# Will this change to a Trainium2 kernel pass its check?

The kernel runs 3 model parts in a row (bertb, ebf, cerebras) on the 8 cores of one Trainium2 chip. It is written with Tile and Bass and kept as a source tree under src/, which a build step joins into one file. The check builds it, runs it in the instruction-level simulator with the race detector on, and compares the outputs with a reference. The source before the change passes.

## The change

~~~diff
--- a/src/bertb/attend.py
+++ b/src/bertb/attend.py
@@ -1,3 +1,4 @@
+from src.bertb import project
 from src.bertb.config import SEG0, T
 from src.bertb.project import windows
 from src.common.types import ACT, ALU, AX
@@ -10,6 +11,8 @@
     return [(q0 + u, min(128, nq - u)) for u in range(0, nq, 128)]
 def unit0(c):
     return sum(len(units(i)) for i in range(c))
+def mix_bank(c):
+    return 7 - c % 2
 def score(k, c, u, half):
     nc, att = k.nc, k.s.att
     head, (q, m) = CHUNKS[c][0], units(c)[u]
@@ -34,14 +37,14 @@
     nc, att = k.nc, k.s.att
     m, g = units(c)[u][1], unit0(c) + u
     nc.tensor.wait_ge(att["nm"], g + 1)
-    if u == 0:
-        nc.tensor.wait_ge(att["rc"], c)
-    row = k.arena.bank(6, 1, m, 128 * u, row0=64)
+    if u == 0 and c >= 2:
+        nc.tensor.wait_ge(att["mv"], c - 1)
+    row = k.arena.bank(mix_bank(c), 1, m, 128 * u, row0=64)
     nc.tensor.matmul(row, k.t["nm"][0:m, g % 4 : g % 4 + 1], k.t["ident"][0:m, 0:m], start=True, stop=True).then_inc(att["rw"], 1)
 def row_copy(k, c):
     head, q0, nq = CHUNKS[c]
     k.nc.scalar.wait_ge(k.s.att["rw"], unit0(c + 1))
-    k.nc.scalar.copy(k.t[f"q{head}"][64:65, q0 : q0 + nq], k.arena.bank(6, 1, nq, row0=64)).then_inc(k.s.att["rc"], 1)
+    k.nc.scalar.copy(k.t[f"q{head}"][64:65, q0 : q0 + nq], k.arena.bank(mix_bank(c), 1, nq, row0=64)).then_inc(k.s.att["rc"], 1)
 def turned(k, c, i):
     nc, att = k.nc, k.s.att
     head, q0, nq = CHUNKS[c]
@@ -65,10 +68,8 @@
     head, _, nq = CHUNKS[c]
     e = N_KEY * c + i
     nc.tensor.wait_ge(att["ex"], e + 1)
-    if i == 0:
-        nc.tensor.wait_ge(att["mv"], c)
     nc.tensor.matmul(
-        k.arena.bank(7, 128, nq), k.t["vab"][:, i, "ab".index(head), :], k.t["pt"][:, e % RING, 0:nq], start=i == 0, stop=i == N_KEY - 1
+        k.arena.bank(mix_bank(c), 128, nq), k.t["vab"][:, i, "ab".index(head), :], k.t["pt"][:, e % RING, 0:nq], start=i == 0, stop=i == N_KEY - 1
     ).then_inc(att["av"], 1)
 def inverse(k, n, c):
     nc, s, att, t = k.nc, k.s, k.s.att, k.t
@@ -76,13 +77,13 @@
     nc.scalar.wait_ge(att["av"], N_KEY * (c + 1))
     if c:
         nc.scalar.wait_ge(att["mv"], c)
-    nc.scalar.activation(out=t["rinv"][:, 0:nq], in_=k.arena.bank(7, 64, nq, row0=64), func=ACT.Ln).then_inc(s.act, 1)
+    nc.scalar.activation(out=t["rinv"][:, 0:nq], in_=k.arena.bank(mix_bank(c), 64, nq, row0=64), func=ACT.Ln).then_inc(s.act, 1)
     nc.scalar.wait_ge(s.act, n.act + 2 * c + 1)
     nc.scalar.activation(out=t["rinv"][:, 0:nq], in_=t["rinv"][:, 0:nq], func=ACT.Exp, scale=-1.0).then_inc(s.act, 1)
 def mix(k, n, c):
     nc, s, att, t = k.nc, k.s, k.s.att, k.t
     head, q0, nq = CHUNKS[c]
-    num, rinv = k.arena.bank(7, 64, nq), t["rinv"][:, 0:nq]
+    num, rinv = k.arena.bank(mix_bank(c), 64, nq), t["rinv"][:, 0:nq]
     nc.vector.wait_ge(s.act, n.act + 2 * c + 2)
     if head == "a":
         nc.vector.tensor_tensor(t["mixa"][:, q0 : q0 + nq], num, rinv, ALU.mult).then_inc(att["mv"], 1)
@@ -100,11 +101,15 @@
             by = lambda ap: ap.rearrange("p (g r q) -> p g r q", g=3, r=8)
         op = nc.vector.tensor_tensor(out, by(num), by(t["kept"][:, half, 0:nq]), ALU.mult)
     op.then_inc(att["mv"], 1)
-def items(c):
-    out = [(score, c, u, half) for u in range(len(units(c))) for half in range(2)]
-    for u in range(len(units(c))):
-        out.insert(min(len(out), 2 * u + 4 + u), (turn, c, u))
-    return out
+def ahead(c, i):
+    u = len(units(c))
+    if i < 8:
+        return [(score, c, j // 2, j % 2) for j in range(2 * u) if 8 * j // (2 * u) == i]
+    return [(turn, c, j) for j in range(u) if (j == u - 1) == (i == 9)]
+def run(k, item):
+    item[0](k, *item[1:])
+    if item[0] is score and item[3] == 1:
+        negate(k, *item[1:3])
 def emit(k, n):
     nc, s = k.nc, k.s
     nc.tensor.wait_ge(s.act, n.act)
@@ -114,29 +119,33 @@
     nc.scalar.wait_ge(s.pe, n.pe)
     nc.vector.wait_ge(s.pe, n.pe)
     nc.vector.memset(k.t["mixa"][:, T:], 0.0)
-    def run(item):
-        f, c, u = item[0], item[1], item[2]
-        f(k, *item[1:])
-        if f is score and item[3] == 1:
-            negate(k, c, u)
-    for item in items(0):
-        run(item)
+    for u in range(2):
+        run(k, (score, 0, u, 0))
+        run(k, (score, 0, u, 1))
+        project.values(k, n, u)
+    turn(k, 0, 0)
+    turn(k, 0, 1)
     row_copy(k, 0)
+    project.values(k, n, 2)
+    nc.tensor.wait_ge(s.act, n.act + 3)
+    n = n._replace(pe=n.pe + 3, act=n.act + 3)
     for c in range(len(CHUNKS)):
-        ahead = items(c + 1) if c + 1 < len(CHUNKS) else []
         turned(k, c, 0)
         turned(k, c, 1)
         for i in range(N_KEY):
             exponential(k, c, i)
-            for item in ahead[len(ahead) * i // 9 : len(ahead) * (i + 1) // 9] if i < 9 else []:
-                run(item)
+            if i == 1 and c:
+                inverse(k, n, c - 1)
+                mix(k, n, c - 1)
+            for item in ahead(c + 1, i) if c + 1 < len(CHUNKS) else ():
+                run(k, item)
             product(k, c, i)
             if i + 2 < N_KEY:
                 turned(k, c, i + 2)
-            if i == N_KEY - 2 and ahead:
-                row_copy(k, c + 1)
-        inverse(k, n, c)
-        mix(k, n, c)
+        if c + 1 < len(CHUNKS):
+            row_copy(k, c + 1)
+    inverse(k, n, c)
+    mix(k, n, c)
     return n._replace(act=n.act + 2 * len(CHUNKS), dve=n.dve + 4)
 def windows_of_a(k, n):
     nc, s, t = k.nc, k.s, k.t
--- a/src/bertb/load.py
+++ b/src/bertb/load.py
@@ -3,10 +3,11 @@
 from src.bertb.plan import B_DOWN, B_O
 def first_act(k):
     nc, s, rows = k.nc, k.s, k.t["rows0"]
-    for i, name in enumerate(("bertb_w_q", "bertb_w_k", "bertb_w_v")):
-        nc.scalar.dma_start(out=k.t["wraw"][:, i], in_=k.ins[name][:, :].rearrange("(k p) n -> p k n", p=128)).then_inc(s.first["wqkv"], 16)
-    for i, name in enumerate(("bertb_b_q", "bertb_b_k", "bertb_b_v")):
-        nc.scalar.dma_start(out=rows[0:1, 192 * i : 192 * i + 192], in_=bass.AP(k.ins[name], 0, [[192, 1], [1, 192]])).then_inc(s.first["row"], 16)
+    for i, name in enumerate("kqv"):
+        w = k.ins[f"bertb_w_{name}"][:, :].rearrange("(k p) n -> p k n", p=128)
+        nc.scalar.dma_start(out=k.t["wkqv"][:, i], in_=w).then_inc(s.first[f"w{name}"], 16)
+        b = bass.AP(k.ins[f"bertb_b_{name}"], 0, [[192, 1], [1, 192]])
+        nc.scalar.dma_start(out=rows[0:1, 192 * i : 192 * i + 192], in_=b).then_inc(s.first["row"], 16)
 def first_sync(k):
     nc, s = k.nc, k.s
     tiles = k.ins["bertb_x"][:, :].rearrange("(t p) d -> p t d", p=128)
--- a/src/bertb/plan.py
+++ b/src/bertb/plan.py
@@ -8,8 +8,7 @@
     first = [
         ("xs", [128, 10, D], BF16, 0),
         ("xT", [128, 6, PAD], BF16, 15360),
-        ("wraw", [128, 3, 6, 192], BF16, 30816),
-        ("wab", [128, 3, 6, 128], BF16, 37728),
+        ("wkqv", [128, 3, 6, 192], BF16, 30816),
         ("ka", [128, T], BF16, 42336),
         ("kb", [128, T], BF16, 44896),
         ("qa", [128, T], BF16, 47456),
@@ -17,7 +16,7 @@
         ("qb", [128, 8 * HALF], BF16, 52608),
         ("vab", [128, 10, 2, 128], BF16, 54080),
         ("recv", [128, 8, LOC], BF16, 59200),
-        ("rows0", [1, 2496], BF16, 62144),
+        ("rows0", [1, 2112], BF16, 62144),
         ("own", [120, 2, D], BF16, 67136),
         ("gm_bm", [120, 2, D], BF16, 70208),
         ("pm", [128, 8], F32, 73280),
@@ -38,9 +37,9 @@
         ("tmp", [120, 2, D], F32, 29472),
     ]
     return A.table(arena, A.WORK, A.END, first + over_xs + ffn)
-PE_PROJECT, PE_VEC, PE_OUT, PE_NORM, PE_UP, PE_DOWN, PE_END = 0, 19, 22, 24, 28, 52, 57
+PE_PROJECT, PE_VEC, PE_ATTEND, PE_OUT, PE_NORM, PE_UP, PE_DOWN, PE_END = 0, 16, 19, 22, 24, 28, 52, 57
 ATT = {"sc": 32, "mx": 32, "nm": 16, "rw": 16, "rc": 5, "st": 50, "ex": 50, "av": 50, "mv": 5}
-RAW, AB, B_O, B_DOWN = 0, 576, 960, 1728
+B_KQV, B_O, B_DOWN = 0, 576, 1344
 def units(ins):
     wo, up, down = ins["bertb_w_o"], ins["bertb_w_up"], ins["bertb_w_down"]
     lo, hi = slice(0, 64), slice(64, 128)
--- a/src/bertb/project.py
+++ b/src/bertb/project.py
@@ -1,9 +1,10 @@
 from concourse import bass
 from src.bertb.config import HEAD, SEG0, T
-from src.bertb.plan import AB, RAW
+from src.bertb.plan import B_KQV
+from src.common.mm import accumulate
 from src.common.types import ACT, ALU
 CHUNKS = ((0, 512), (512, 512), (1024, 256))
-SELECT = 12
+SELECT = 8
 def frames(k, n):
     nc, s, t = k.nc, k.s, k.t
     nc.gpsimd.wait_ge(s.pool, n.pool)
@@ -17,23 +18,16 @@
         nc.gpsimd.memset(t[name][64:65, :], 1.0).then_inc(s.pool, 1)
     return n._replace(pool=n.pool + 8)
 def select(k, n):
-    nc, s, t = k.nc, k.s, k.t
-    h, not_h = 0, 1
-    raw = t["rows0"][0:1, RAW:AB].rearrange("p (i c) -> p i c", i=3)
-    ab = t["rows0"][0:1, AB : AB + 384].rearrange("p (i c) -> p i c", i=3)
-    par = t["par"]
-    pairs = [(t["wab"][:, i], t["wraw"][:, i], 128) for i in range(3)] + [(ab, raw, 1)]
+    nc, s, par = k.nc, k.s, k.t["par"]
+    rows = k.t["rows0"][0:1, B_KQV : B_KQV + 576].rearrange("p (i c) -> p i c", i=3)
+    nc.vector.wait_ge(s.first["row"], 48)
     nc.vector.wait_ge(s.dve, n.dve)
-    nc.vector.wait_ge(s.first["wqkv"], 48)
-    nc.vector.wait_ge(s.first["row"], 48)
-    for out, src, p in pairs:
-        nc.vector.tensor_scalar(out[:, :, 0:64], src[:, :, 0:64], par[0:p, not_h : not_h + 1], None, ALU.mult).then_inc(s.dve, 1)
-    for out, src, p in pairs:
-        nc.vector.tensor_copy(out[:, :, 64:128], src[:, :, 64:128]).then_inc(s.dve, 1)
-    for i, (out, src, p) in enumerate(pairs):
-        nc.vector.wait_ge(s.dve, n.dve + 1 + i)
-        nc.vector.scalar_tensor_tensor(out[:, :, 0:64], src[:, :, 128:192], par[0:p, h : h + 1], out[:, :, 0:64], ALU.mult, ALU.add).then_inc(s.dve, 1)
-    return n._replace(dve=n.dve + SELECT)
+    for i, (w, p) in enumerate([(rows, 1)] + [(k.t["wkqv"][:, i], 128) for i in range(3)]):
+        if i:
+            nc.vector.wait_ge(s.first["w" + "kqv"[i - 1]], 16)
+        nc.vector.tensor_scalar(w[:, :, 0:64], w[:, :, 0:64], par[0:p, 1:2], None, ALU.mult).then_inc(s.dve, 1)
+        nc.vector.wait_ge(s.dve, n.dve + 2 * i + 1)
+        nc.vector.scalar_tensor_tensor(w[:, :, 0:64], w[:, :, 128:192], par[0:p, 0:1], w[:, :, 0:64], ALU.mult, ALU.add).then_inc(s.dve, 1)
 def transposes(k, n, lo, hi):
     nc, s, t = k.nc, k.s, k.t
     for i in range(lo, hi):
@@ -46,60 +40,36 @@
         op.then_inc(s.pe, 1)
         src = k.arena.bank16(bank, 128, 768).rearrange("p (c q) -> p c q", c=6)
         dst = t["xT"][:, :, 128 * i : 128 * i + 128]
+        pe = n.pe + i + 2 * (i // 4) + 1
         if i % 2:
-            nc.scalar.wait_ge(s.pe, n.pe + groups_before(i) + 1)
+            nc.scalar.wait_ge(s.pe, pe)
             nc.scalar.copy(dst, src).then_inc(s.act, 1)
         else:
-            nc.vector.wait_ge(s.pe, n.pe + groups_before(i) + 1)
+            nc.vector.wait_ge(s.pe, pe)
             nc.vector.tensor_copy(dst, src).then_inc(s.dve, 1)
-def groups_before(i):
-    return i + 3 * (i // 4)
 def evacs(i):
-    return i // 2 + 1 + 3 * (i // 4) + (SELECT if i % 2 == 0 and i >= 4 else 0)
+    return i // 2 + 1 + 2 * (i // 4) + (SELECT if i % 2 == 0 and i >= 4 else 0)
 def chunk(k, n, c):
     nc, s, t = k.nc, k.s, k.t
     lo, size = CHUNKS[c]
-    tiles = size // 128
     done = min(4 * c + 4, 10)
-    for j in range(3):
-        g = 3 * c + j
-        bank = 4 + g % 4
-        pe = n.pe + done + g + 1
-        before = n._replace(act=n.act + done // 2 + g, dve=n.dve + SELECT + done // 2 + g)
+    for j in range(2):
+        g = 2 * c + j
+        if c == 0:
+            nc.tensor.wait_ge(s.dve, n.dve + 2 + 4 + 2 * j)
         if j == 0:
-            nc.tensor.wait_ge(s.act, before.act)
-            nc.tensor.wait_ge(s.dve, before.dve)
-        elif g >= 4:
-            was = n.act + min(4 * ((g - 4) // 3) + 4, 10) // 2 + g - 3
-            nc.tensor.wait_ge(s.act, was)
-            nc.tensor.wait_ge(s.dve, was - n.act + n.dve + SELECT)
-        if j < 2:
-            w = 1 - j
-            ps = k.arena.bank(bank, 128, size)
-            for c6 in range(6):
-                nc.tensor.matmul(ps, t["wab"][:, w, c6, :], t["xT"][:, c6, lo : lo + size], start=c6 == 0, stop=False)
-            nc.tensor.matmul(ps, t["rows0"][0:1, AB + 128 * w : AB + 128 * w + 128], t["ones"][0:1, 0:size], start=False, stop=True).then_inc(s.pe, 1)
-        else:
-            for i in range(tiles):
-                ps = k.arena.bank(bank, 128, 128, 128 * i)
-                for c6 in range(6):
-                    nc.tensor.matmul(ps, t["xT"][:, c6, lo + 128 * i : lo + 128 * i + 128], t["wab"][:, 2, c6, :], start=c6 == 0, stop=False)
-                op = nc.tensor.matmul(ps, t["ones"][0:1, 0:128], t["rows0"][0:1, AB + 256 : AB + 384], start=False, stop=True)
-            op.then_inc(s.pe, 1)
-        nc.vector.wait_ge(s.pe, pe)
-        nc.scalar.wait_ge(s.pe, pe)
-        a, b = k.arena.bank(bank, 64, size), k.arena.bank(bank, 64, size, row0=64)
-        if j == 0:
-            nc.vector.tensor_copy(t["ka"][0:64, lo : lo + size], a).then_inc(s.dve, 1)
-            nc.scalar.copy(t["kb"][0:64, lo : lo + size], b).then_inc(s.act, 1)
-        elif j == 1:
-            nc.vector.tensor_scalar(t["qa"][0:64, lo : lo + size], a, 0.125, None, ALU.mult).then_inc(s.dve, 1)
-            nc.scalar.activation(out=t["qbn"][:, lo : lo + size], in_=b, func=ACT.Copy, scale=0.125).then_inc(s.act, 1)
-        else:
-            v = k.arena.bank(bank, 128, 128 * tiles).rearrange("p (i h c) -> p i h c", i=tiles, h=2)
-            out = t["vab"][:, 4 * c : 4 * c + tiles, :, 0:HEAD]
-            nc.vector.tensor_copy(out[0:64], v[0:64]).then_inc(s.dve, 1)
-            nc.scalar.copy(out[64:128], v[64:128]).then_inc(s.act, 1)
+            nc.tensor.wait_ge(s.act, n.act + done // 2 + g)
+            nc.tensor.wait_ge(s.dve, n.dve + done // 2 + g + (SELECT if c else 0))
+        ps = k.arena.bank(4 + g % 4, 128, size)
+        accumulate(nc, ps, [(t["wkqv"][:, j, i, 0:128], t["xT"][:, i, lo : lo + size]) for i in range(6)], stop=False)
+        bias = t["rows0"][0:1, B_KQV + 192 * j : B_KQV + 192 * j + 128]
+        accumulate(nc, ps, [(bias, t["ones"][0:1, 0:size])], start=False).then_inc(s.pe, 1)
+        nc.vector.wait_ge(s.pe, n.pe + done + g + 1)
+        nc.scalar.wait_ge(s.pe, n.pe + done + g + 1)
+        a, b = (t["ka"], t["kb"]) if j == 0 else (t["qa"], t["qbn"])
+        scale = 0.125 if j else 1.0
+        nc.vector.tensor_scalar(a[0:64, lo : lo + size], ps[0:64], scale, None, ALU.mult).then_inc(s.dve, 1)
+        nc.scalar.activation(out=b[0:64, lo : lo + size], in_=ps[64:128], func=ACT.Copy, scale=scale).then_inc(s.act, 1)
 def emit(k, n):
     k.nc.tensor.wait_ge(k.s.pool, 4)
     for c in range(3):
@@ -107,7 +77,21 @@
         if c == 0:
             select(k, n._replace(dve=n.dve + 2))
         chunk(k, n, c)
-    return n._replace(pe=n.pe + 19, act=n.act + 14, dve=n.dve + 14 + SELECT)
+    return n._replace(pe=n.pe + 16, act=n.act + 11, dve=n.dve + 11 + SELECT)
+def values(k, n, c):
+    nc, s, t = k.nc, k.s, k.t
+    lo, size = CHUNKS[c]
+    tiles = size // 128
+    if c == 2:
+        nc.tensor.wait_ge(s.act, n.act + 1)
+    for i in range(tiles):
+        ps = k.arena.bank(4 + c % 2, 128, 128, 128 * i)
+        accumulate(nc, ps, [(t["xT"][:, j, lo + 128 * i : lo + 128 * i + 128], t["wkqv"][:, 2, j, 0:128]) for j in range(6)], stop=False)
+        op = accumulate(nc, ps, [(t["ones"][0:1, 0:128], t["rows0"][0:1, B_KQV + 384 : B_KQV + 512])], start=False)
+    op.then_inc(s.pe, 1)
+    nc.scalar.wait_ge(s.pe, n.pe + c + 1)
+    v = k.arena.bank(4 + c % 2, 128, size).rearrange("p (i h c) -> p i h c", i=tiles, h=2)
+    nc.scalar.copy(t["vab"][:, 4 * c : 4 * c + tiles, :, 0:HEAD], v).then_inc(s.act, 1)
 def half_of_b(k, n):
     nc, s, par = k.nc, k.s, k.t["par"]
     nc.vector.memset(k.t["qbn"][:, T:], 0.0).then_inc(s.dve, 1)
--- a/src/common/sems.py
+++ b/src/common/sems.py
@@ -14,7 +14,7 @@
     done: object
 ATT = ("sc", "mx", "nm", "rw", "rc", "st", "ex", "av", "mv")
 RX = ("mix0", "key0", "key1", "val0", "val1", "hand", "mix2", "row2", "stat2", "sum2", "out0", "out1", "out2", "seg2")
-FIRST = ("pid", "wqkv", "x0", "x1", "x2", "x3", "x4", "vec", "row", "rows0", "xpad", "own", "bcast", "pbpad", "row1", "row2", "vec2", "xs2", "ebf_bias0", "ebf_bias1")
+FIRST = ("pid", "wk", "wq", "wv", "x0", "x1", "x2", "x3", "x4", "vec", "row", "rows0", "xpad", "own", "bcast", "pbpad", "row1", "row2", "vec2", "xs2", "ebf_bias0", "ebf_bias1")
 def alloc(tc):
     new = tc.alloc_semaphore
     return Sems(
~~~

## Review

The change moves the value projection into the attention stage, merges wraw and wab into wkqv, and alternates banks 6 and 7 through mix_bank. Which files make up the source tree, so that the plan and the callers can be opened?

~~~text
$ wc -l src/*
    1 src/NAME
  149 src/bertb/attend.py
   14 src/bertb/config.py
  114 src/bertb/ffn.py
   30 src/bertb/load.py
   10 src/bertb/output.py
   58 src/bertb/plan.py
  130 src/bertb/project.py
  206 src/build.py
   38 src/cerebras/attend.py
   10 src/cerebras/config.py
   34 src/cerebras/load.py
   92 src/cerebras/mlp.py
   27 src/cerebras/out.py
    9 src/cerebras/output.py
   60 src/cerebras/plan.py
   53 src/cerebras/project.py
   33 src/common/arena.py
   43 src/common/consts.py
   29 src/common/exchange.py
    9 src/common/kernel.py
   10 src/common/mm.py
   23 src/common/norm.py
   32 src/common/sems.py
   41 src/common/stream.py
   12 src/common/transpose.py
   14 src/common/types.py
   33 src/common/vec.py
   82 src/ebf/attend.py
   15 src/ebf/config.py
   45 src/ebf/conv.py
   66 src/ebf/gate.py
   24 src/ebf/hand.py
   11 src/ebf/load.py
   71 src/ebf/merge.py
   60 src/ebf/mlp.py
   21 src/ebf/norm_in.py
    9 src/ebf/output.py
   89 src/ebf/plan.py
   70 src/ebf/project.py
   24 src/ebf/taps.py
   15 src/main.py
  117 src/schedule.py
 2033 total
~~~

The listing shows bertb/attend.py at 149 lines and schedule.py at 117 lines. What do the lines of bertb/attend.py order today between score, row, turn, product and inverse?

~~~text
$ cat -n src/bertb/attend.py | sed -n '1,80p'
1	from src.bertb.config import SEG0, T
2	from src.bertb.project import windows
3	from src.common.types import ACT, ALU, AX
4	CHUNKS = (("a", 0, 256), ("a", 256, 512), ("a", 768, 512), ("b", 256, 480), ("b", 0, 256))
5	N_KEY = T // 128
6	N_UNIT = sum(-(-q // 128) for _, _, q in CHUNKS)
7	RING = 4
8	def units(c):
9	    _, q0, nq = CHUNKS[c]
10	    return [(q0 + u, min(128, nq - u)) for u in range(0, nq, 128)]
11	def unit0(c):
12	    return sum(len(units(i)) for i in range(c))
13	def score(k, c, u, half):
14	    nc, att = k.nc, k.s.att
15	    head, (q, m) = CHUNKS[c][0], units(c)[u]
16	    j = 2 * (unit0(c) + u) + half
17	    banks = k.arena.bank(2 * (j % 2), m, 1024).rearrange("p (b x) -> p b x", b=2)
18	    if j >= 2:
19	        nc.tensor.wait_ge(att["mx"], j - 1)
20	    for b in range(2):
21	        key = 640 * half + 320 * b
22	        op = nc.tensor.matmul(banks[:, b, 0:320], k.t[f"q{head}"][:, q : q + m], k.t[f"k{head}"][:, key : key + 320], start=True, stop=True)
23	    op.then_inc(att["sc"], 1)
24	    nc.vector.wait_ge(att["sc"], j + 1)
25	    nc.vector.tensor_reduce(k.t["pm"][0:m, j % 8 : j % 8 + 1], banks[:, :, 0:320], AX.XY, ALU.max).then_inc(att["mx"], 1)
26	def negate(k, c, u):
27	    nc, att = k.nc, k.s.att
28	    m, g = units(c)[u][1], unit0(c) + u
29	    nc.vector.wait_ge(att["mx"], 2 * g + 2)
30	    if g >= 4:
31	        nc.vector.wait_ge(att["rw"], g - 3)
32	    nc.vector.tensor_reduce(k.t["nm"][0:m, g % 4 : g % 4 + 1], k.t["pm"][0:m, 2 * g % 8 : 2 * g % 8 + 2], AX.X, ALU.max, negate=True).then_inc(att["nm"], 1)
33	def turn(k, c, u):
34	    nc, att = k.nc, k.s.att
35	    m, g = units(c)[u][1], unit0(c) + u
36	    nc.tensor.wait_ge(att["nm"], g + 1)
37	    if u == 0:
38	        nc.tensor.wait_ge(att["rc"], c)
39	    row = k.arena.bank(6, 1, m, 128 * u, row0=64)
40	    nc.tensor.matmul(row, k.t["nm"][0:m, g % 4 : g % 4 + 1], k.t["ident"][0:m, 0:m], start=True, stop=True).then_inc(att["rw"], 1)
41	def row_copy(k, c):
42	    head, q0, nq = CHUNKS[c]
43	    k.nc.scalar.wait_ge(k.s.att["rw"], unit0(c + 1))
44	    k.nc.scalar.copy(k.t[f"q{head}"][64:65, q0 : q0 + nq], k.arena.bank(6, 1, nq, row0=64)).then_inc(k.s.att["rc"], 1)
45	def turned(k, c, i):
46	    nc, att = k.nc, k.s.att
47	    head, q0, nq = CHUNKS[c]
48	    e = N_KEY * c + i
49	    if i == 0:
50	        nc.tensor.wait_ge(att["rc"], c + 1)
51	    if e >= 2:
52	        nc.tensor.wait_ge(att["ex"], e - 1)
53	    nc.tensor.matmul(
54	        k.arena.bank(4 + e % 2, 128, nq), k.t[f"k{head}"][:, 128 * i : 128 * i + 128], k.t[f"q{head}"][:, q0 : q0 + nq], start=True, stop=True
55	    ).then_inc(att["st"], 1)
56	def exponential(k, c, i):
57	    nc, att = k.nc, k.s.att
58	    nq, e = CHUNKS[c][2], N_KEY * c + i
59	    nc.scalar.wait_ge(att["st"], e + 1)
60	    if e >= RING:
61	        nc.scalar.wait_ge(att["av"], e - RING + 1)
62	    nc.scalar.activation(out=k.t["pt"][:, e % RING, 0:nq], in_=k.arena.bank(4 + e % 2, 128, nq), func=ACT.Exp).then_inc(att["ex"], 1)
63	def product(k, c, i):
64	    nc, att = k.nc, k.s.att
65	    head, _, nq = CHUNKS[c]
66	    e = N_KEY * c + i
67	    nc.tensor.wait_ge(att["ex"], e + 1)
68	    if i == 0:
69	        nc.tensor.wait_ge(att["mv"], c)
70	    nc.tensor.matmul(
71	        k.arena.bank(7, 128, nq), k.t["vab"][:, i, "ab".index(head), :], k.t["pt"][:, e % RING, 0:nq], start=i == 0, stop=i == N_KEY - 1
72	    ).then_inc(att["av"], 1)
73	def inverse(k, n, c):
74	    nc, s, att, t = k.nc, k.s, k.s.att, k.t
75	    nq = CHUNKS[c][2]
76	    nc.scalar.wait_ge(att["av"], N_KEY * (c + 1))
77	    if c:
78	        nc.scalar.wait_ge(att["mv"], c)
79	    nc.scalar.activation(out=t["rinv"][:, 0:nq], in_=k.arena.bank(7, 64, nq, row0=64), func=ACT.Ln).then_inc(s.act, 1)
80	    nc.scalar.wait_ge(s.act, n.act + 2 * c + 1)
~~~

Lines 13 to 72 show score in banks 0 to 3, turned in banks 4 and 5 guarded by att ex, the max row in bank 6 and the product in bank 7, with product at i equal to 0 waiting for mv. What follows in mix, emit and windows_of_a?

~~~text
$ cat -n src/bertb/attend.py | sed -n '80,149p'
80	    nc.scalar.wait_ge(s.act, n.act + 2 * c + 1)
81	    nc.scalar.activation(out=t["rinv"][:, 0:nq], in_=t["rinv"][:, 0:nq], func=ACT.Exp, scale=-1.0).then_inc(s.act, 1)
82	def mix(k, n, c):
83	    nc, s, att, t = k.nc, k.s, k.s.att, k.t
84	    head, q0, nq = CHUNKS[c]
85	    num, rinv = k.arena.bank(7, 64, nq), t["rinv"][:, 0:nq]
86	    nc.vector.wait_ge(s.act, n.act + 2 * c + 2)
87	    if head == "a":
88	        nc.vector.tensor_tensor(t["mixa"][:, q0 : q0 + nq], num, rinv, ALU.mult).then_inc(att["mv"], 1)
89	        return
90	    dve = n.dve + 2 * (c - 3)
91	    for half in range(2):
92	        nc.vector.tensor_scalar(t["kept"][:, half, 0:nq], rinv, t["par"][0:64, 1 - half : 2 - half], None, ALU.mult).then_inc(s.dve, 1)
93	    for half in range(2):
94	        nc.vector.wait_ge(s.dve, dve + 1 + half)
95	        out = t["send"][64:128]
96	        if q0 == 0:
97	            out, by = out[:, :, 32 * half : 32 * half + 32], lambda ap: ap.rearrange("p (r q) -> p r q", r=8)
98	        else:
99	            out = out[:, :, 64:].rearrange("p r (g q) -> p g r q", g=3)[:, :, :, 20 * half : 20 * half + 20]
100	            by = lambda ap: ap.rearrange("p (g r q) -> p g r q", g=3, r=8)
101	        op = nc.vector.tensor_tensor(out, by(num), by(t["kept"][:, half, 0:nq]), ALU.mult)
102	    op.then_inc(att["mv"], 1)
103	def items(c):
104	    out = [(score, c, u, half) for u in range(len(units(c))) for half in range(2)]
105	    for u in range(len(units(c))):
106	        out.insert(min(len(out), 2 * u + 4 + u), (turn, c, u))
107	    return out
108	def emit(k, n):
109	    nc, s = k.nc, k.s
110	    nc.tensor.wait_ge(s.act, n.act)
111	    nc.tensor.wait_ge(s.dve, n.dve)
112	    nc.tensor.wait_ge(s.pool, 12)
113	    nc.scalar.preload_act_table_set("natural_log_exp_and_others")
114	    nc.scalar.wait_ge(s.pe, n.pe)
115	    nc.vector.wait_ge(s.pe, n.pe)
116	    nc.vector.memset(k.t["mixa"][:, T:], 0.0)
117	    def run(item):
118	        f, c, u = item[0], item[1], item[2]
119	        f(k, *item[1:])
120	        if f is score and item[3] == 1:
121	            negate(k, c, u)
122	    for item in items(0):
123	        run(item)
124	    row_copy(k, 0)
125	    for c in range(len(CHUNKS)):
126	        ahead = items(c + 1) if c + 1 < len(CHUNKS) else []
127	        turned(k, c, 0)
128	        turned(k, c, 1)
129	        for i in range(N_KEY):
130	            exponential(k, c, i)
131	            for item in ahead[len(ahead) * i // 9 : len(ahead) * (i + 1) // 9] if i < 9 else []:
132	                run(item)
133	            product(k, c, i)
134	            if i + 2 < N_KEY:
135	                turned(k, c, i + 2)
136	            if i == N_KEY - 2 and ahead:
137	                row_copy(k, c + 1)
138	        inverse(k, n, c)
139	        mix(k, n, c)
140	    return n._replace(act=n.act + 2 * len(CHUNKS), dve=n.dve + 4)
141	def windows_of_a(k, n):
142	    nc, s, t = k.nc, k.s, k.t
143	    nc.gpsimd.wait_ge(s.att["mv"], 3)
144	    nc.gpsimd.wait_ge(s.pool, n.pool)
145	    send = t["send"][0:64]
146	    nc.gpsimd.tensor_copy(send[:, :, 0:64], t["mixa"][:, 0:SEG0].rearrange("p (r q) -> p r q", r=8)).then_inc(s.pool, 1)
147	    segs = windows(t["mixa"], SEG0 - 4, 40).rearrange("p (g r) q -> p g r q", g=3)
148	    nc.gpsimd.tensor_copy(send[:, :, 64:].rearrange("p r (g q) -> p g r q", g=3), segs).then_inc(s.pool, 1)
149	    return n._replace(pool=n.pool + 2)
~~~

On the projection side, values now runs from attend. What do frames and transposes do, and which engine and counts do they use in project.py?

~~~text
$ cat -n src/bertb/project.py | sed -n '1,70p'
1	from concourse import bass
2	from src.bertb.config import HEAD, SEG0, T
3	from src.bertb.plan import AB, RAW
4	from src.common.types import ACT, ALU
5	CHUNKS = ((0, 512), (512, 512), (1024, 256))
6	SELECT = 12
7	def frames(k, n):
8	    nc, s, t = k.nc, k.s, k.t
9	    nc.gpsimd.wait_ge(s.pool, n.pool)
10	    for name in ("qa", "ka", "kb", "qb"):
11	        nc.gpsimd.memset(t[name][64:128, :], 0.0).then_inc(s.pool, 1)
12	    nc.gpsimd.wait_ge(s.pool, n.pool + 4)
13	    for head in range(2):
14	        nc.gpsimd.memset(t["vab"][:, :, head, HEAD:], 1.0).then_inc(s.pool, 1)
15	    nc.gpsimd.wait_ge(s.pool, n.pool + 6)
16	    for name in ("ka", "kb"):
17	        nc.gpsimd.memset(t[name][64:65, :], 1.0).then_inc(s.pool, 1)
18	    return n._replace(pool=n.pool + 8)
19	def select(k, n):
20	    nc, s, t = k.nc, k.s, k.t
21	    h, not_h = 0, 1
22	    raw = t["rows0"][0:1, RAW:AB].rearrange("p (i c) -> p i c", i=3)
23	    ab = t["rows0"][0:1, AB : AB + 384].rearrange("p (i c) -> p i c", i=3)
24	    par = t["par"]
25	    pairs = [(t["wab"][:, i], t["wraw"][:, i], 128) for i in range(3)] + [(ab, raw, 1)]
26	    nc.vector.wait_ge(s.dve, n.dve)
27	    nc.vector.wait_ge(s.first["wqkv"], 48)
28	    nc.vector.wait_ge(s.first["row"], 48)
29	    for out, src, p in pairs:
30	        nc.vector.tensor_scalar(out[:, :, 0:64], src[:, :, 0:64], par[0:p, not_h : not_h + 1], None, ALU.mult).then_inc(s.dve, 1)
31	    for out, src, p in pairs:
32	        nc.vector.tensor_copy(out[:, :, 64:128], src[:, :, 64:128]).then_inc(s.dve, 1)
33	    for i, (out, src, p) in enumerate(pairs):
34	        nc.vector.wait_ge(s.dve, n.dve + 1 + i)
35	        nc.vector.scalar_tensor_tensor(out[:, :, 0:64], src[:, :, 128:192], par[0:p, h : h + 1], out[:, :, 0:64], ALU.mult, ALU.add).then_inc(s.dve, 1)
36	    return n._replace(dve=n.dve + SELECT)
37	def transposes(k, n, lo, hi):
38	    nc, s, t = k.nc, k.s, k.t
39	    for i in range(lo, hi):
40	        bank = i % 4
41	        nc.tensor.wait_ge(s.first[f"x{i // 2}"], 16)
42	        if i >= 4:
43	            nc.tensor.wait_ge(s.act if i % 2 else s.dve, (n.act if i % 2 else n.dve) + evacs(i - 4))
44	        for c in range(6):
45	            op = nc.tensor.transpose(k.arena.bank16(bank, 128, 128, 128 * c), t["xs"][:, i, 128 * c : 128 * c + 128], t["ident"][:])
46	        op.then_inc(s.pe, 1)
47	        src = k.arena.bank16(bank, 128, 768).rearrange("p (c q) -> p c q", c=6)
48	        dst = t["xT"][:, :, 128 * i : 128 * i + 128]
49	        if i % 2:
50	            nc.scalar.wait_ge(s.pe, n.pe + groups_before(i) + 1)
51	            nc.scalar.copy(dst, src).then_inc(s.act, 1)
52	        else:
53	            nc.vector.wait_ge(s.pe, n.pe + groups_before(i) + 1)
54	            nc.vector.tensor_copy(dst, src).then_inc(s.dve, 1)
55	def groups_before(i):
56	    return i + 3 * (i // 4)
57	def evacs(i):
58	    return i // 2 + 1 + 3 * (i // 4) + (SELECT if i % 2 == 0 and i >= 4 else 0)
59	def chunk(k, n, c):
60	    nc, s, t = k.nc, k.s, k.t
61	    lo, size = CHUNKS[c]
62	    tiles = size // 128
63	    done = min(4 * c + 4, 10)
64	    for j in range(3):
65	        g = 3 * c + j
66	        bank = 4 + g % 4
67	        pe = n.pe + done + g + 1
68	        before = n._replace(act=n.act + done // 2 + g, dve=n.dve + SELECT + done // 2 + g)
69	        if j == 0:
70	            nc.tensor.wait_ge(s.act, before.act)
~~~

What do the rest of chunk, emit, half_of_b and windows hold in lines 70 to 130?

~~~text
$ cat -n src/bertb/project.py | sed -n '70,130p'
70	            nc.tensor.wait_ge(s.act, before.act)
71	            nc.tensor.wait_ge(s.dve, before.dve)
72	        elif g >= 4:
73	            was = n.act + min(4 * ((g - 4) // 3) + 4, 10) // 2 + g - 3
74	            nc.tensor.wait_ge(s.act, was)
75	            nc.tensor.wait_ge(s.dve, was - n.act + n.dve + SELECT)
76	        if j < 2:
77	            w = 1 - j
78	            ps = k.arena.bank(bank, 128, size)
79	            for c6 in range(6):
80	                nc.tensor.matmul(ps, t["wab"][:, w, c6, :], t["xT"][:, c6, lo : lo + size], start=c6 == 0, stop=False)
81	            nc.tensor.matmul(ps, t["rows0"][0:1, AB + 128 * w : AB + 128 * w + 128], t["ones"][0:1, 0:size], start=False, stop=True).then_inc(s.pe, 1)
82	        else:
83	            for i in range(tiles):
84	                ps = k.arena.bank(bank, 128, 128, 128 * i)
85	                for c6 in range(6):
86	                    nc.tensor.matmul(ps, t["xT"][:, c6, lo + 128 * i : lo + 128 * i + 128], t["wab"][:, 2, c6, :], start=c6 == 0, stop=False)
87	                op = nc.tensor.matmul(ps, t["ones"][0:1, 0:128], t["rows0"][0:1, AB + 256 : AB + 384], start=False, stop=True)
88	            op.then_inc(s.pe, 1)
89	        nc.vector.wait_ge(s.pe, pe)
90	        nc.scalar.wait_ge(s.pe, pe)
91	        a, b = k.arena.bank(bank, 64, size), k.arena.bank(bank, 64, size, row0=64)
92	        if j == 0:
93	            nc.vector.tensor_copy(t["ka"][0:64, lo : lo + size], a).then_inc(s.dve, 1)
94	            nc.scalar.copy(t["kb"][0:64, lo : lo + size], b).then_inc(s.act, 1)
95	        elif j == 1:
96	            nc.vector.tensor_scalar(t["qa"][0:64, lo : lo + size], a, 0.125, None, ALU.mult).then_inc(s.dve, 1)
97	            nc.scalar.activation(out=t["qbn"][:, lo : lo + size], in_=b, func=ACT.Copy, scale=0.125).then_inc(s.act, 1)
98	        else:
99	            v = k.arena.bank(bank, 128, 128 * tiles).rearrange("p (i h c) -> p i h c", i=tiles, h=2)
100	            out = t["vab"][:, 4 * c : 4 * c + tiles, :, 0:HEAD]
101	            nc.vector.tensor_copy(out[0:64], v[0:64]).then_inc(s.dve, 1)
102	            nc.scalar.copy(out[64:128], v[64:128]).then_inc(s.act, 1)
103	def emit(k, n):
104	    k.nc.tensor.wait_ge(k.s.pool, 4)
105	    for c in range(3):
106	        transposes(k, n, 4 * c, min(4 * c + 4, 10))
107	        if c == 0:
108	            select(k, n._replace(dve=n.dve + 2))
109	        chunk(k, n, c)
110	    return n._replace(pe=n.pe + 19, act=n.act + 14, dve=n.dve + 14 + SELECT)
111	def half_of_b(k, n):
112	    nc, s, par = k.nc, k.s, k.t["par"]
113	    nc.vector.memset(k.t["qbn"][:, T:], 0.0).then_inc(s.dve, 1)
114	    nc.vector.wait_ge(s.act, n.act)
115	    nc.vector.wait_ge(s.dve, n.dve + 1)
116	    out = k.t["qb"][0:64, :]
117	    tokens = k.t["qbn"][:, 0:SEG0].rearrange("p (r q) -> p r q", r=8)
118	    parts = (
119	        (out[:, 0:256].rearrange("p (r q) -> p r q", r=8), lambda half: tokens[:, :, 32 * half : 32 * half + 32]),
120	        (out[:, 256:].rearrange("p (w q) -> p w q", w=24), lambda half: windows(k.t["qbn"], SEG0 - 4 + 20 * half, 20)),
121	    )
122	    for dst, src in parts:
123	        nc.vector.tensor_scalar(dst, src(0), par[0:64, 1:2], None, ALU.mult).then_inc(s.dve, 1)
124	    for i, (dst, src) in enumerate(parts):
125	        nc.vector.wait_ge(s.dve, n.dve + 2 + i)
126	        nc.vector.scalar_tensor_tensor(dst, src(1), par[0:64, 0:1], dst, ALU.mult, ALU.add).then_inc(s.dve, 1)
127	    return n._replace(dve=n.dve + 5)
128	def windows(tensor, first, width):
129	    rows, cols = tensor.shape
130	    return bass.AP(tensor, first, [[cols, rows], [32, 24], [1, width]])
~~~

attend.py lines 108 to 140 and project.py lines 7 to 130 were shown: emit of projection ends at pe 19, act 14, and n.dve + 14 + SELECT, and attention waits for pool 12. In which order does schedule.py run these parts, and which counts does it hand on?

~~~text
$ cat -n src/schedule.py | sed -n '1,80p'
1	from contextlib import ExitStack
2	from src.bertb import attend, ffn, load, output, project
3	from src.bertb import plan as bertb_plan
4	from src.cerebras import attend as cer_attend
5	from src.cerebras import load as cer_load
6	from src.cerebras import mlp as cer_mlp
7	from src.cerebras import out as cer_out
8	from src.cerebras import output as cer_output
9	from src.cerebras import plan as cer_plan
10	from src.cerebras import project as cer_project
11	from src.common import arena as A
12	from src.common import consts, exchange, sems, stream, vec
13	from src.common.kernel import Kernel
14	from src.common.types import BF16, Counts
15	from src.ebf import attend as ebf_attend
16	from src.ebf import conv, gate, hand, merge, mlp, norm_in, taps
17	from src.ebf import load as ebf_load
18	from src.ebf import output as ebf_output
19	from src.ebf import plan as ebf_plan
20	from src.ebf import project as ebf_project
21	def run(tc, ins, outs):
22	    nc = tc.nc
23	    with ExitStack() as stack:
24	        arena = A.Arena(nc, stack)
25	        t = consts.tensors(arena) | bertb_plan.tensors(arena) | ebf_plan.tensors(arena) | cer_plan.tensors(arena)
26	        shapes = {"y0": [1280, 768], "y1": [768, 768], "y2": [256, 1536], "y1_all": [256, 768], "xpad": [264, 768], "pbpad": [12, ebf_plan.PB]}
27	        dram = {name: nc.dram_tensor(f"{name}_rows", shape, BF16) for name, shape in shapes.items()}
28	        pid = nc.sync.partition_id()
29	        units = stream.place(arena, bertb_plan.units(ins) + ebf_plan.units(ins, dram["pbpad"], pid) + cer_plan.units(ins, pid))
30	        k = Kernel(nc, sems.alloc(tc), t, units, arena, ins, dram)
31	        done = {(k.s.done, i + 1): [dram[f"y{i}"][:]] for i in range(3)}
32	        done[k.s.done, 3] += [x[:] for x in (*t.values(), *(u.tensor for u in units.values()), arena.psum)]
33	        done[k.s.done, 3] += [dram[x][:] for x in ("y1_all", "xpad", "pbpad")]
34	        with tc.tile_critical(name="stack", done=done):
35	            n = bertb(k, pid)
36	            n = ebf(k, n, pid)
37	            cerebras(k, n, pid)
38	        store(tc, outs, dram)
39	def bertb(k, pid):
40	    nc, s, t = k.nc, k.s, k.t
41	    n = Counts()
42	    consts.load_id(nc, s, t)
43	    load.first_act(k)
44	    load.first_sync(k)
45	    n = consts.emit(nc, s, n, t)
46	    load.rows_sync(k)
47	    load.own_sync(k, pid)
48	    vec.load(nc, s, k.ins, t["vec_rows"])
49	    cer_load.columns(k, pid)
50	    ebf_load.position_bias(k)
51	    stream.load(nc, s, [u for u in k.u.values() if u.after <= bertb_plan.PE_OUT])
52	    n = project.frames(k, n)
53	    n = project.emit(k, n)
54	    n = project.half_of_b(k, n)
55	    n = vec.transpose(nc, s, n, k.arena, t["vec_rows"], t["ident"], t["vec"], 0)
56	    n = taps.gate(k, n)
57	    n = attend.emit(k, n)
58	    n = attend.windows_of_a(k, n)
59	    nc.gpsimd.wait_ge(s.att["mv"], len(attend.CHUNKS))
60	    nc.gpsimd.wait_ge(s.pool, n.pool)
61	    exchange.scatter(k, t["recv"][:], t["send"][:].rearrange("p r q -> p (r q)"), "mix0", "R p (S f) -> S p R f")
62	    n = taps.merge(k, n)
63	    n = ffn.project(k, n)
64	    nc.sync.wait_ge(s.pe, n.pe)
65	    ebf_load.rows(k)
66	    stream.load(nc, s, [u for u in k.u.values() if bertb_plan.PE_OUT < u.after <= ebf_plan.PE_CONV])
67	    n = ffn.norm_a(k, n)
68	    before_up = n
69	    ffn.up(k, n)
70	    n = ffn.down(k, before_up)
71	    n = ffn.norm_m(k, n)
72	    n = taps.select(k, n)
73	    return n
74	def ebf(k, n, pid):
75	    n = norm_in.emit(k, n)
76	    n = ebf_project.keys(k, n)
77	    n = ebf_project.values(k, n)
78	    ebf_project.send(k, n)
79	    output.send(k, n)
80	    n = ebf_project.queries(k, n)
~~~

Where does bertb/plan.py place wraw, wab, rows0, pt, rinv, kept and the neighbours, and what do PE_VEC and ATT hold?

~~~text
$ cat -n src/bertb/plan.py | sed -n '1,58p'
1	from concourse import bass
2	from src.bertb.config import D, HALF, LOC, T
3	from src.common import arena as A
4	from src.common.stream import Unit, by_chunks
5	from src.common.types import BF16, F32
6	PAD = T + 8
7	def tensors(arena):
8	    first = [
9	        ("xs", [128, 10, D], BF16, 0),
10	        ("xT", [128, 6, PAD], BF16, 15360),
11	        ("wraw", [128, 3, 6, 192], BF16, 30816),
12	        ("wab", [128, 3, 6, 128], BF16, 37728),
13	        ("ka", [128, T], BF16, 42336),
14	        ("kb", [128, T], BF16, 44896),
15	        ("qa", [128, T], BF16, 47456),
16	        ("qbn", [64, PAD], BF16, 50016),
17	        ("qb", [128, 8 * HALF], BF16, 52608),
18	        ("vab", [128, 10, 2, 128], BF16, 54080),
19	        ("recv", [128, 8, LOC], BF16, 59200),
20	        ("rows0", [1, 2496], BF16, 62144),
21	        ("own", [120, 2, D], BF16, 67136),
22	        ("gm_bm", [120, 2, D], BF16, 70208),
23	        ("pm", [128, 8], F32, 73280),
24	        ("nm", [128, 16], BF16, 73312),
25	        ("y0", [120, 2, D], BF16, 73568),
26	    ]
27	    over_xs = [
28	        ("pt", [128, 4, 512], BF16, 0),
29	        ("mixa", [64, PAD], BF16, 4096),
30	        ("send", [128, 8, LOC], BF16, 6688),
31	        ("rinv", [64, 512], F32, 9632),
32	        ("kept", [64, 2, 480], F32, 11680),
33	    ]
34	    ffn = [
35	        ("zhat", [120, 2, D], BF16, 15360),
36	        ("x1T", [128, 6, LOC], BF16, 18432),
37	        ("hidT", [128, 24, LOC], BF16, 20640),
38	        ("tmp", [120, 2, D], F32, 29472),
39	    ]
40	    return A.table(arena, A.WORK, A.END, first + over_xs + ffn)
41	PE_PROJECT, PE_VEC, PE_OUT, PE_NORM, PE_UP, PE_DOWN, PE_END = 0, 19, 22, 24, 28, 52, 57
42	ATT = {"sc": 32, "mx": 32, "nm": 16, "rw": 16, "rc": 5, "st": 50, "ex": 50, "av": 50, "mv": 5}
43	RAW, AB, B_O, B_DOWN = 0, 576, 960, 1728
44	def units(ins):
45	    wo, up, down = ins["bertb_w_o"], ins["bertb_w_up"], ins["bertb_w_down"]
46	    lo, hi = slice(0, 64), slice(64, 128)
47	    out = []
48	    for h in range(2):
49	        a = bass.AP(wo, 128 * h * D, [[D, 64], [192 * D, 4], [1, D]])
50	        b = bass.AP(wo, 64 * D, [[D, 64], [192 * D, 4], [1, D]])
51	        out.append(Unit(f"bertb_wo{h}", [128, 4, D], [(lo, a), (hi, b)], PE_NORM))
52	    for b in range(4):
53	        src = up[:, 768 * b : 768 * b + 768].rearrange("(k p) n -> p k n", p=128)
54	        out.append(Unit(f"bertb_up{b}", [128, 6, 768], by_chunks(src, 3), PE_UP + 6 * b + 6))
55	    for b in range(4):
56	        src = down[768 * b : 768 * b + 768, :].rearrange("(k p) n -> p k n", p=128)
57	        out.append(Unit(f"bertb_down{b}", [128, 6, D], by_chunks(src, 3), PE_DOWN + b + 1 + b // 3))
58	    return out
~~~

Which queue loads wqkv and row, and what writes rows0 beyond the first 576 entries in bertb/load.py?

~~~text
$ cat -n src/bertb/load.py | sed -n '1,30p'
1	from concourse import bass
2	from src.bertb.config import D, SEG0, SEGS, WIN
3	from src.bertb.plan import B_DOWN, B_O
4	def first_act(k):
5	    nc, s, rows = k.nc, k.s, k.t["rows0"]
6	    for i, name in enumerate(("bertb_w_q", "bertb_w_k", "bertb_w_v")):
7	        nc.scalar.dma_start(out=k.t["wraw"][:, i], in_=k.ins[name][:, :].rearrange("(k p) n -> p k n", p=128)).then_inc(s.first["wqkv"], 16)
8	    for i, name in enumerate(("bertb_b_q", "bertb_b_k", "bertb_b_v")):
9	        nc.scalar.dma_start(out=rows[0:1, 192 * i : 192 * i + 192], in_=bass.AP(k.ins[name], 0, [[192, 1], [1, 192]])).then_inc(s.first["row"], 16)
10	def first_sync(k):
11	    nc, s = k.nc, k.s
12	    tiles = k.ins["bertb_x"][:, :].rearrange("(t p) d -> p t d", p=128)
13	    for i in range(5):
14	        nc.sync.dma_start(out=k.t["xs"][:, 2 * i : 2 * i + 2, :], in_=tiles[:, 2 * i : 2 * i + 2, :]).then_inc(s.first[f"x{i}"], 16)
15	def rows_sync(k):
16	    nc, s = k.nc, k.s
17	    for col, name in ((B_O, "bertb_b_o"), (B_DOWN, "bertb_b_down")):
18	        nc.sync.dma_start(out=k.t["rows0"][0:1, col : col + D], in_=bass.AP(k.ins[name], 0, [[D, 1], [1, D]])).then_inc(s.first["rows0"], 16)
19	    for i, name in enumerate(("bertb_g_m", "bertb_b_m")):
20	        nc.sync.dma_start(out=k.t["gm_bm"][:, i, :], in_=bass.AP(k.ins[name], 0, [[0, 120], [1, D]])).then_inc(s.first["bcast"], 16)
21	def own_sync(k, pid):
22	    nc, s, x, own, pad = k.nc, k.s, k.ins["bertb_x"], k.t["own"], k.dram["xpad"]
23	    last = SEG0 + 256 * (SEGS - 1) - 4
24	    nc.sync.dma_start(out=pad[0:260, :], in_=x[last : last + 260, :]).then_inc(s.first["xpad"], 16)
25	    nc.sync.dma_start(out=pad[260:264, :], in_=x[0:4, :]).then_inc(s.first["xpad"], 16)
26	    nc.sync.dma_start(out=own[0:64, 0, :], in_=x[bass.ds(pid * 64, 64), :]).then_inc(s.first["own"], 16)
27	    for g in range(2):
28	        nc.sync.dma_start(out=own[WIN * g : WIN * g + WIN, 1, :], in_=x[bass.ds(pid * 32 + (SEG0 + 256 * g - 4), WIN), :]).then_inc(s.first["own"], 16)
29	    nc.sync.wait_ge(s.first["xpad"], 32)
30	    nc.sync.dma_start(out=own[2 * WIN : 3 * WIN, 1, :], in_=pad[bass.ds(pid * 32, WIN), :]).then_inc(s.first["own"], 16)
~~~

The plan places wraw at 30816 and wab at 37728, and attention follows vec.transpose and taps.gate. Open hazards: counts of pe, act and dve handed on; banks 4 to 7 between values, vec and turned; mix_bank row sharing; wkqv lifetime. Which banks and waits does vec.transpose use?

~~~text
$ cat -n src/common/vec.py | sed -n '1,33p'
1	from concourse import bass
2	COLUMNS = [
3	    ("bertb_b_up", 24), ("ebf_g_a", 6), ("ebf_b_a", 6), ("ebf_g_g", 6), ("ebf_b_g", 6), ("ebf_b_q", 6), ("ebf_b_k", 6),
4	    ("ebf_b_in", 24), ("ebf_b_o", 6), ("ebf_b_out", 6), ("bertb_g_a", 6), ("bertb_b_a", 6), ("ebf_g_m", 6), ("ebf_b_m", 6), (None, 8),
5	    ("ebf_g_s", 12), ("ebf_b_s", 12), ("ebf_taps", 84), ("ebf_b_mup", 12), (None, 8),
6	    ("ebf_merge_taps", 36), ("cerebras_g_a", 12), ("cerebras_b_a", 12), ("cerebras_g_m", 12), ("cerebras_b_m", 12),
7	    ("cerebras_b_q", 2), ("cerebras_b_k", 2), ("cerebras_b_up", 6), (None, 34),
8	]
9	BY_CORE = ("cerebras_b_q", "cerebras_b_k")
10	N_DMA = sum(name is not None for name, _ in COLUMNS) - len(BY_CORE)
11	def column(name):
12	    c = 0
13	    for other, n in COLUMNS:
14	        if other == name:
15	            return c
16	        c += n
17	    raise KeyError(name)
18	def load(nc, s, ins, rows):
19	    nc.sync.wait_ge(s.dve, 1)
20	    for name, n in COLUMNS:
21	        if name and name not in BY_CORE:
22	            c = column(name)
23	            nc.sync.dma_start(out=rows[c % 128 : c % 128 + n, c // 128, :], in_=bass.AP(ins[name], 0, [[128, n], [1, 128]])).then_inc(
24	                s.first["vec"], 16
25	            )
26	def transpose(nc, s, n, arena, rows, ident, vec, bank):
27	    nc.tensor.wait_ge(s.first["vec"], 16 * N_DMA)
28	    nc.tensor.wait_ge(s.first["vec2"], 64)
29	    for i in range(3):
30	        nc.tensor.transpose(arena.bank16(bank, 128, 128, 128 * i), rows[:, i, :], ident[:]).then_inc(s.pe, 1)
31	    nc.vector.wait_ge(s.pe, n.pe + 3)
32	    nc.vector.tensor_copy(vec[:], arena.bank16(bank, 128, 384)).then_inc(s.dve, 1)
33	    return n._replace(pe=n.pe + 3, dve=n.dve + 1)
~~~

Which waits on pe and act do ffn.project and norm_a hold?

~~~text
$ cat -n src/bertb/ffn.py | sed -n '1,60p'
1	from src.bertb.config import D, EPS, LOC, TILES
2	from src.bertb.plan import B_DOWN, B_O
3	from src.common import norm, stream, transpose
4	from src.common.types import ACT, ALU
5	from src.common.vec import column
6	ORDER = (1, 0)
7	def pair(k, bank, m):
8	    return k.arena.bank(bank, m, 1024).rearrange("p (b x) -> p b x", b=2)[:, :, 0:384]
9	def halves(ap):
10	    return ap.rearrange("p (b x) -> p b x", b=2)
11	def project(k, n):
12	    nc, s, t = k.nc, k.s, k.t
13	    wo = [k.u[f"bertb_wo{h}"] for h in range(2)]
14	    nc.tensor.wait_ge(s.first["own"], 64)
15	    nc.tensor.wait_ge(s.first["rows0"], 32)
16	    nc.tensor.wait_ge(s.att["mx"], 2 * 16)
17	    for i in ORDER:
18	        m = TILES[i][1]
19	        for b in range(2):
20	            ps = pair(k, 2 * i, m)[:, b]
21	            nc.tensor.matmul(ps, t["ident"][0:m, 0:m], t["own"][0:m, i, 384 * b : 384 * b + 384], start=True, stop=False)
22	            nc.tensor.matmul(ps, t["ones"][0:1, 0:m], t["rows0"][0:1, B_O + 384 * b : B_O + 384 * b + 384], start=False, stop=False)
23	    for w in wo:
24	        stream.arrived(nc.tensor, s, w)
25	    nc.tensor.wait_ge(s.rx["mix0"], 16)
26	    for i in ORDER:
27	        first, m = TILES[i]
28	        for r in range(8):
29	            for b in range(2):
30	                op = nc.tensor.matmul(
31	                    pair(k, 2 * i, m)[:, b], t["recv"][:, r, first : first + m], wo[r % 2].tensor[:, r // 2, 384 * b : 384 * b + 384], start=False, stop=r == 7
32	                )
33	        op.then_inc(s.pe, 1)
34	    return n._replace(pe=n.pe + 2)
35	def norm_a(k, n):
36	    nc, s, t = k.nc, k.s, k.t
37	    gain = [t["vec"][:, column("bertb_g_a") + c : column("bertb_g_a") + c + 1] for c in range(6)]
38	    bias = [t["vec"][:, column("bertb_b_a") + c : column("bertb_b_a") + c + 1] for c in range(6)]
39	    for o, i in enumerate(ORDER):
40	        m = TILES[i][1]
41	        nc.vector.wait_ge(s.pe, n.pe - 1 + o)
42	        norm.stats(nc, s, n.dve + 3 * o, n.pool + 3 * o, pair(k, 2 * i, m), t["stat"], m, 16 * i, EPS, t["par"])
43	    for o, i in enumerate(ORDER):
44	        m = TILES[i][1]
45	        nc.scalar.wait_ge(s.pool, n.pool + 3 * o + 3)
46	        norm.normalize(nc, s, halves(t["zhat"][0:m, i, :]), pair(k, 2 * i, m), t["stat"], m, 16 * i)
47	    for o, i in enumerate(ORDER):
48	        first, m = TILES[i]
49	        outs = [t["x1T"][:, c, first : first + m] for c in range(6)]
50	        nc.tensor.wait_ge(s.act, n.act + o + 1)
51	        transpose.to_psum(nc, s, k.arena, t["zhat"][:, i, :], t["ident"], m, (4 + 2 * o, 5 + 2 * o))
52	        nc.vector.wait_ge(s.pe, n.pe + 2 * o + 1)
53	        transpose.out_dve(nc, s, k.arena, outs, gain, bias, m, 4 + 2 * o)
54	        nc.scalar.wait_ge(s.pe, n.pe + 2 * o + 2)
55	        transpose.out_act(nc, s, k.arena, outs, gain, bias, m, 5 + 2 * o)
56	    return n._replace(dve=n.dve + 12, pool=n.pool + 6, act=n.act + 8, pe=n.pe + 4)
57	def up(k, n):
58	    nc, s, t = k.nc, k.s, k.t
59	    nc.tensor.wait_ge(s.dve, n.dve)
60	    nc.tensor.wait_ge(s.act, n.act)
~~~

Those lines close several counts: vec.py lines 28 to 33 use pe plus 3, and norm_a waits on n.pe and n.act.

## Verdict

1. The change selects weights in place in wkqv, moves values behind the first scores, and alternates banks 7 and 6 by chunk, with inverse and mix delayed to i = 1 of the next chunk.
2. Counts: pe is 16 + 3 + 3 = 22, which is PE_OUT; act is 11 + 3 + 10 = 24, as the old 14 + 10. Eight select increments match SELECT, and chunk 0 waits dve 6 for k and 8 for q.
3. Memory: wkqv ends at 30816 + 6912 = 37728, below ka at 42336. rows0 ends at 62144 + 4224 = 66368, below own at 67136. kept ends at 11680 + 3840 = 15520, over xT from 15360; its writes follow act counts behind the last values copy.
4. Banks 4 and 5: values 2 waits act + 1, and turned follows act + 3, so the copies into vab precede the products.
5. Heaviest risk: the product lost its mv wait. turn(c, 0) now waits mv c - 1, hence mix(c - 2), the last reader of that bank, is done; turned waits rc c + 1, so row_copy precedes the product.
6. nm slots: negate waits rw g - 3, met by turns of the previous chunk. mix at i = 1 needs products already issued, so no cycle appears.

Forecast: passes.

## The check

~~~text
tile_stack_bertb_ebf_cerebras.py: 41 modules, 1862 lines
Relative error of output 0 in the simulator: 3.541e-03
Relative error of output 1 in the simulator: 5.658e-03
Relative error of output 2 in the simulator: 6.309e-03
1 passed
~~~

## What the pass rests on

The check passed with errors up to 6.309e-03 on output 2. The mv wait in turn likely has a second guard, since negate follows mix on the vector engine, whereas the act wait after values 2 appears to stand alone for bank 4. Does the kernel fail when that wait is taken away?

In emit of attend.py the tensor engine waits for act n.act + 3 after values 2. values 2 fills 256 columns of bank 4, and turned(0, 0) writes the same 256 columns next. Its other wait, rc 1, is met by row_copy(0), which the scalar engine runs before the last values copy. Without the act wait nothing orders the copy into vab before the overwrite of bank 4.

~~~diff
--- a/src/bertb/attend.py
+++ b/src/bertb/attend.py
@@ -127,7 +127,6 @@
     turn(k, 0, 1)
     row_copy(k, 0)
     project.values(k, n, 2)
-    nc.tensor.wait_ge(s.act, n.act + 3)
     n = n._replace(pe=n.pe + 3, act=n.act + 3)
     for c in range(len(CHUNKS)):
         turned(k, c, 0)
~~~

Data race: the race detector likely reports RaceCondition on psum bank 4, between the scalar engine's copy in values at c = 2 and the tensor engine's matmul in turned for chunk 0, tile 0.

~~~text
tile_stack_bertb_ebf_cerebras.py: 41 modules, 1861 lines
E   concourse.bass_interp.WorkerRaceCondition: Worker process crashed during simulation: 1 (exit code 1), 2 (exit code 1), 3 (exit code 1), 4 (exit code 1), 5 (exit code 1), 6 (exit code 1), 7 (exit code 1), 8 (exit code 1)
E   Worker 1 raised bass_rust.PsumBankConflict: PSUM bank conflict (core 0): Activation READ(psum) and the earlier PE WRITE(psum) both use PSUM bank 4, partitions 0-31, and nothing orders them: the earlier instruction is PE instruction #186 and engine Activation is only synchronized with PE instructions through #185. Two engines may not access one 2048-byte PSUM bank within the same 32-partition quadrant at the same time, reads included and whether or not their bytes overlap (here partitions 0-127 on PE and 0-127 on Activation): the bank is one single-ported RAM per partition and the hardware does not arbitrate. On trn2 the NEFF runs to completion and NRT reports TRAINIUM_NC_ERROR_TYPE_PSUM_COLLISION (NRT_EXEC_COMPLETED_WITH_ERR, code 1004), a colliding read can return corrupted data and a colliding Activation or DVE write is mostly dropped; measured for every pairing of a PE write, an Activation read or write and a DVE read or write in one block, clean across quadrants and across banks. Order the two with a semaphore wait, or put them on different banks. (neuron-cc's scheduler fence
E   Prior Instruction I-674 :  PE Matmult wait:S[att_rc]>=1 out=[dt.float32@psum_set+2048:[[4096, 128], [1, 256]]] in=[dt.bfloat16@timed_kernel/qa_109_set:[[1280, 128], [1, 256]], dt.bfloat16@timed_kernel/ka_107_set:[[1280, 128], [1, 128]]] start_tensor_calc=True stop_tensor_calc=True tile_size=(128, 128) tile_position=(0, 0)  update:S[att_st]++1 layer=timed_kernel
E   Current Instruction I-672 : ACT TensorCopy wait:S[pe]>=22 out=[dt.bfloat16@timed_kernel/vab_112_set+2048:[[2560, 128], [128, 4], [1, 64]]] in=[dt.float32@psum_set+2048:[[4096, 128], [1, 256]]]  update:S[act]++1 layer=timed_kernel
E   Prior WRITE AP: PhysicalAccessPattern(ap=[[4096, 128], [1, 256]], offset=2048, dtype=dt.float32, dynamic_ap_info=None, memref='psum', memsetref='psum_set', shape_register=None, bass_ap=None)
E   Current READ AP: PhysicalAccessPattern(ap=[[4096, 128], [1, 256]], offset=2048, dtype=dt.float32, dynamic_ap_info=None, memref='psum', memsetref='psum_set', shape_register=None, bass_ap=None)
E   Prior Instruction Traceback:
E     File "test_sim_stack_bertb_ebf_cerebras.py", line 1161, in test_tile_stack_bertb_ebf_cerebras
E       _rtest()
E     File "test_sim_stack_bertb_ebf_cerebras.py", line 867, in test_tile_stack_bertb_ebf_cerebras
E       _ret = tile_stack_bertb_ebf_cerebras_kernel(tc, ins, outs)
E     File "src/main.py:15, in tile_stack_bertb_ebf_cerebras_kernel
E       schedule__run(tc, ins, outs)
E     File "src/schedule.py:35, in schedule__run
E       n = schedule__bertb(k, pid)
E     File "src/schedule.py:57, in schedule__bertb
E       n = bertb_attend__emit(k, n)
E     File "src/bertb/attend.py:132, in bertb_attend__emit
E       bertb_attend__turned(k, c, 0)
E     File "src/bertb/attend.py:56, in bertb_attend__turned
E       nc.tensor.matmul(
E   Current Instruction Traceback:
E     File "test_sim_stack_bertb_ebf_cerebras.py", line 1161, in test_tile_stack_bertb_ebf_cerebras
E       _rtest()
E     File "test_sim_stack_bertb_ebf_cerebras.py", line 867, in test_tile_stack_bertb_ebf_cerebras
E       _ret = tile_stack_bertb_ebf_cerebras_kernel(tc, ins, outs)
E     File "src/main.py:15, in tile_stack_bertb_ebf_cerebras_kernel
E       schedule__run(tc, ins, outs)
E     File "src/schedule.py:35, in schedule__run
E       n = schedule__bertb(k, pid)
E     File "src/schedule.py:57, in schedule__bertb
E       n = bertb_attend__emit(k, n)
E     File "src/bertb/attend.py:129, in bertb_attend__emit
E       bertb_project__values(k, n, 2)
E     File "src/bertb/project.py:94, in bertb_project__values
E       nc.scalar.copy(t["vab"][:, 4 * c : 4 * c + tiles, :, 0:bertb_config__HEAD], v).then_inc(s.act, 1)
E   (The other workers' errors are in this exception's `raised`, and on stderr.)
1 failed
~~~

## Why

In src/bertb/attend.py, `emit` makes the tensor engine wait for act `n.act + 3` after `values` at c = 2, so the scalar copy from bank 4 into `vab` ends before `turned(0, 0)` writes that bank. With that wait removed, the run stopped with `PsumBankConflict` on the bank and the two instructions that the try had named: the matmul waited for `att_rc` >= 1, the copy for `pe` >= 22. The runs do not isolate the banks alternated by `mix_bank`, the `mv` wait in `turn`, or the in-place selection in `wkqv`.

In both passing versions the tensor engine waited for the last value copies out of bank 4 before `turned(0, 0)` wrote there (on act, and before the change on dve too); without the act wait the changed kernel failed.

Read before the verdict: src/bertb/attend.py:1-80, src/bertb/attend.py:80-149, src/bertb/project.py:1-70, src/bertb/project.py:70-130, src/schedule.py:1-80, src/bertb/plan.py:1-58, src/bertb/load.py:1-30, src/common/vec.py:1-33, src/bertb/ffn.py:1-60.
